# Will this change to a Trainium2 kernel pass its check?

The kernel runs 3 model parts in a row (switch, bloom560, glmedge) on the 8 cores of one Trainium2 chip. It is written with Tile and Bass and kept as a source tree under src/, which a build step joins into one file. The check builds it, runs it in the instruction-level simulator with the race detector on, and compares the outputs with a reference. The source before the change passes.

## The change

~~~diff
--- a/src/glmedge/mlp.py
+++ b/src/glmedge/mlp.py
@@ -52,6 +52,8 @@
     return ticks
 def down(k, hid):
     nc, a, pe = k.nc, k.a, k.pe
+    for n in range(2):
+        residual(k, n)
     for n, cols in enumerate(PIECES):
         out = a.bank(BANKS[n])[:, 0 : cols.stop - cols.start]
         for m in range(FT):
--- a/src/glmedge/sections.py
+++ b/src/glmedge/sections.py
@@ -6,7 +6,7 @@
 def feed(k):
     with section(
         k, "glm_mlp",
-        pe="ps w3g w3u x4n x4 hid3 wd3 ident",
+        pe="ps w3g w3u x4n x4 hid3 wd3 ident pick3 y1b_0 y1b_1",
         act="ps gate3 x4 zeros",
         dve="ps gate3 hid3",
     ):
@@ -23,7 +23,6 @@
     with section(k, "glm_sum", pe="ps same16 parts3_0 parts3_1 parts3_2 parts3_3 parts3_4 pick3 y1b_0 y1b_1", act="ps zeros", dve="ps"):
         touch(k, spare=6)
         for n in range(2):
-            mlp.residual(k, n)
             mlp.add_up(k, n)
         for n in range(2, 5):
             mlp.residual(k, n)
--- a/src/switch/attention.py
+++ b/src/switch/attention.py
@@ -12,7 +12,7 @@
         self.s, self.p, self.pt, self.nat, self.negm, self.rec, self.back = a.s1, a.p1, a.pt1, a.nat1, a.negm1, a.rec1, a.flip
         self.tokens, self.ones, self.ready = tokens, ones, ready
     def v(self, n):
-        self.v1[n] = qkv.values(self.k, n, qkv.project_v(self.k, n, self.tokens, range(4)), self.ones)
+        self.v1[n] = qkv.values(self.k, n, qkv.project_v(self.k, n, self.tokens, range(0 if n else 2, 4)), self.ones)
     def second_q(self):
         k = self.k
         tick = qkv.queries(k, 1, qkv.project(k, qkv.Q, 1, self.tokens), on_act=False)
--- a/src/switch/sections.py
+++ b/src/switch/sections.py
@@ -76,12 +76,13 @@
         for b in range(3):
             x.out(1, b)
         second_k = qkv.project(k, qkv.K, 1, x)
+        k.pool.wait(nc.tensor, got_w[qkv.V])
+        qkv.project_v(k, 0, x, range(2))
         k.pool.wait(nc.vector, first)
         own = qkv.own(k, 0, queries)
         keys.append(qkv.keys(k, 1, second_k, on_act=True))
         for ticket in got_b:
             nc.vector.wait_ge(*ticket)
-        k.pool.wait(nc.tensor, got_w[qkv.V])
         attention.Attention(k, x, ones, {0: [*keys, (k.dve, own)]}, late).run()
 def dispatch(k):
     a = k.a
~~~

## Review

The change moves residual of pieces 0 and 1 from the glm_sum section into down, and moves the first half of project_v ahead in the switch section. What do residual, down and add_up in src/glmedge/mlp.py write, and on which banks?

~~~text
$ cat -n src/glmedge/mlp.py | sed -n '1,80p'
1	from src.common.arena import BF
2	from src.common.columns import eight
3	from src.common.kernel import ACTF, ALU
4	from src.common.order import finished
5	from src.glmedge.config import FT, KT, PIECES
6	BANKS = (2, 7, 3, 4, 5)
7	class Fold:
8	    def __init__(self, k, w):
9	        self.k, self.w, self.ticks = k, w, {}
10	    def multiply(self, tiles=range(KT), on_dve=False):
11	        k, s, v, w = self.k, self.k.nc.scalar, self.k.nc.vector, self.w
12	        for t in tiles:
13	            x, g = w[:, 0, t, :], eight(k.a, "glmedge_g_m", t)
14	            self.ticks[t] = (k.dve, k.dve(v.tensor_scalar_mul(x, x, g))) if on_dve else (k.act, k.act(s.activation(x, x, ACTF.Copy, scale=g)))
15	    def add(self, tiles=range(KT), done=0):
16	        k, v, w = self.k, self.k.nc.vector, self.w
17	        for t in tiles:
18	            if t >= done:
19	                counter, tick = self.ticks[t]
20	                counter.wait(v, tick)
21	            last = v.scalar_tensor_tensor(w[:, 0, t, :], w[:, 1, t, :], eight(k.a, "glmedge_g_m", t, 1), w[:, 0, t, :], op0=ALU.mult, op1=ALU.add)
22	        k.dve(last)
23	def turn(k):
24	    nc, a, act = k.nc, k.a, k.act
25	    ticks = []
26	    for half, bank in enumerate((5, 6)):
27	        out = a.bank(bank, dtype=BF)[:, 0:512]
28	        for t in range(4):
29	            last = nc.tensor.transpose(out[:, 128 * t : 128 * t + 128], a.x4n[:, 4 * half + t :: KT], a.ident[:])
30	        k.pe.wait(nc.scalar, k.pe(last))
31	        ticks.append(act(nc.scalar.copy(a.x4[:, 4 * half : 4 * half + 4, :], out.rearrange("p (k r) -> p k r", k=4))))
32	    return ticks
33	def gate_up(k, turned):
34	    nc, a, pe, v, s, dve, act = k.nc, k.a, k.pe, k.nc.vector, k.nc.scalar, k.dve, k.act
35	    hid = a.hid3[:].rearrange("p m t -> p (m t)")
36	    ticks = []
37	    for i, w in enumerate((a.w3g, a.w3u)):
38	        for first, n in ((0, 4), (4, 2)):
39	            for m in range(first, first + n):
40	                out = a.bank(3 + 2 * i + first // 4)[:, 128 * (m % 4) : 128 * (m % 4) + 128]
41	                for t in range(KT):
42	                    act.wait(nc.tensor, turned[i or t // 4])
43	                    last = nc.tensor.matmul(out, w[:, 0, t, m::FT], a.x4[:, t, :], start=t == 0, stop=t == KT - 1)
44	            tick = pe(last)
45	            pe.wait(v if i else s, tick)
46	            lo, hi = 128 * first, 128 * (first + n)
47	            if i == 0:
48	                gate = act(s.activation(a.gate3[:, lo:hi], a.bank(3 + first // 4)[:, 0 : hi - lo], ACTF.Silu))
49	            else:
50	                act.wait(v, gate)
51	                ticks.append(dve(v.tensor_tensor(hid[:, lo:hi], a.gate3[:, lo:hi], a.bank(5 + first // 4)[:, 0 : hi - lo], op=ALU.mult)))
52	    return ticks
53	def down(k, hid):
54	    nc, a, pe = k.nc, k.a, k.pe
55	    for n, cols in enumerate(PIECES):
56	        out = a.bank(BANKS[n])[:, 0 : cols.stop - cols.start]
57	        for m in range(FT):
58	            k.dve.wait(nc.tensor, hid[m // 4])
59	            last = nc.tensor.matmul(out, a.hid3[:, m, :], a.wd3[:, m, cols], start=m == 0, stop=m == FT - 1)
60	        eng, c, copy = (nc.scalar, k.act, nc.scalar.copy) if n % 2 else (nc.vector, k.dve, nc.vector.tensor_copy)
61	        pe.wait(eng, pe(last))
62	        c(copy(getattr(a, f"part3_{n}")[:], out), by=2)
63	        finished(k, c, f"part3_{n}", before=1)
64	def rows(n):
65	    return slice(32 * (n // 2), 32 * (n // 2) + 16)
66	def pieces(k):
67	    return [(getattr(k.a, f"y2_{n}")[rows(n), :], cols) for n, cols in enumerate(PIECES)]
68	def total(k, n):
69	    return k.a.bank(n % 2)[rows(n), 0 : PIECES[n].stop - PIECES[n].start]
70	def residual(k, n):
71	    cols, y1b = slice(PIECES[n].start % 1024, (PIECES[n].stop - 1) % 1024 + 1), (k.a.y1b_0, k.a.y1b_1)
72	    k.nc.tensor.matmul(total(k, n), k.a.pick3[0:32, :], y1b[cols.start // 512][0:32, cols.start % 512 : (cols.stop - 1) % 512 + 1], start=True, stop=False)
73	def add_up(k, n):
74	    nc, a = k.nc, k.a
75	    tick = k.pe(nc.tensor.matmul(total(k, n), a.same16[:], getattr(a, f"parts3_{n}")[:], start=False, stop=True))
76	    eng, c, copy = (nc.scalar, k.act, nc.scalar.copy) if n % 2 else (nc.vector, k.dve, nc.vector.tensor_copy)
77	    k.pe.wait(eng, tick)
78	    c(copy(getattr(a, f"y2_{n}")[rows(n), :], total(k, n)), by=2)
79	    finished(k, c, f"y2_{n}", before=1)
~~~

residual opens matmul groups in bank 0 and bank 1 (lines 69 and 72) and add_up closes them. Down itself uses banks 2, 7, 3, 4 and 5. What stands between down and glm_sum in src/glmedge/sections.py?

~~~text
$ cat -n src/glmedge/sections.py | sed -n '1,70p'
1	from src.bloom560 import mlp as bloom_mlp
2	from src.bloom560.config import FT
3	from src.common.order import finished, section
4	from src.common.warm import touch
5	from src.glmedge import mlp
6	def feed(k):
7	    with section(
8	        k, "glm_mlp",
9	        pe="ps w3g w3u x4n x4 hid3 wd3 ident",
10	        act="ps gate3 x4 zeros",
11	        dve="ps gate3 hid3",
12	    ):
13	        touch(k, act="y2_1 y2_3", dve="y2_0 y2_2 y2_4", spare=None)
14	        finished(k, k.act, "y2_1", "y2_3")
15	        finished(k, k.dve, "y2_0", "y2_2", "y2_4")
16	        k.nc.scalar.preload_act_table_set("silu_and_others")
17	        turned = mlp.turn(k)
18	        bloom_mlp.down(k, 0, 1, range(10, FT))
19	        bloom_mlp.round_own(k, 1, bloom_mlp.add_partial(k, 1))
20	        finished(k, k.pe, "hid2", "pr_1", "wd2_2", "wd2_3")
21	        mlp.down(k, mlp.gate_up(k, turned))
22	def finish(k):
23	    with section(k, "glm_sum", pe="ps same16 parts3_0 parts3_1 parts3_2 parts3_3 parts3_4 pick3 y1b_0 y1b_1", act="ps zeros", dve="ps"):
24	        touch(k, spare=6)
25	        for n in range(2):
26	            mlp.residual(k, n)
27	            mlp.add_up(k, n)
28	        for n in range(2, 5):
29	            mlp.residual(k, n)
30	        for n in range(2, 5):
31	            mlp.add_up(k, n)
~~~

feed runs mlp.down last (line 21). In src/switch/sections.py, what stands ahead of the moved project_v and the moved wait on got_w?

~~~text
$ cat -n src/switch/sections.py | sed -n '1,80p'
1	from itertools import chain
2	from src.bloom560 import load as bloom_load
3	from src.bloom560 import prepare
4	from src.common import columns, constants
5	from src.common.norm import LN_EXP
6	from src.common.order import finished, section
7	from src.common.stream import landed, rest
8	from src.common.warm import touch, warm
9	from src.switch import attention, experts, front, load, outproj, qkv, route
10	def attend(k):
11	    nc, a = k.nc, k.a
12	    with section(
13	        k, "switch_attention",
14	        pe="ps ident zeros six x1all h1t w_raw qa1 qb1 k1 p1 pt1 v1 nat1 flip",
15	        act="ps x1all junk_s r1 colv h1t qf1 k1 v1 s1 negm1 p1 pt1 mix1b",
16	        dve="ps counti row16 colv x1all junk_v r1 h1t side k1 qf1 qa1 qb1 bias_a bias_b s1 negm1 pt1 rec1 nat1 mix1b",
17	        pool=constants.ALL + " w_raw six wext2 v1 got1a wo1",
18	    ):
19	        got_s = columns.load_sixes(k)
20	        nc.scalar.preload_act_table_set(LN_EXP)
21	        first = constants.begin(k)
22	        k.pool.wait(nc.tensor, first)
23	        warm(k, 3, 12)
24	        got_i = k.load_index()
25	        got_x = front.load_x(k, 0, 2) | front.load_x(k, 2, 2)
26	        got_w = qkv.load_w(k, qkv.K)
27	        got_x |= front.load_x(k, 4, 4)
28	        got_w |= qkv.load_w(k, qkv.Q, qkv.V)
29	        k.pid, k.pid_sp = k.find(nc.vector, got_i), k.find(nc.sync, got_i)
30	        k.half, k.half_sp = k.pid % 2, k.pid_sp % 2
31	        got_w = qkv.own_first(k, got_w, k.find(nc.gpsimd, got_i) % 2)
32	        x = front.Tokens(k, got_x)
33	        for i in range(4):
34	            x.square(i)
35	            if i % 2:
36	                x.rstd(i // 2)
37	        nc.tensor.wait_ge(*got_s)
38	        sixes = columns.turn_sixes(k, a.bank(1))
39	        for i in range(4):
40	            x.scale(i)
41	            if i % 2:
42	                x.turn(i // 2)
43	        gain = columns.copy_sixes(k, a.bank(1), sixes)
44	        warm(k, 3, 5)
45	        got_b = load.load_bias(k)
46	        load.load_out_projection(k)
47	        load.load_own_tokens(k)
48	        route.load_gates(k)
49	        load.load_expert(k, "gate")
50	        columns.load_rest(k)
51	        load.load_expert(k, "up")
52	        for engine in (nc.scalar, nc.vector):
53	            k.dve.wait(engine, gain)
54	        for b in (1, 0, 2):
55	            x.out(0, b)
56	        k.pool.wait(nc.tensor, got_w[qkv.K])
57	        first_k = qkv.project(k, qkv.K, 0, x)
58	        k.pool.wait(nc.tensor, got_w[qkv.Q])
59	        first_q = qkv.project(k, qkv.Q, 0, x)
60	        for i in range(4, 8):
61	            x.square(i)
62	        x.rstd(2)
63	        x.rstd(3)
64	        for i in range(4, 8):
65	            x.scale(i)
66	            if i % 2:
67	                x.turn(i // 2)
68	        k.dve.wait(nc.gpsimd, k.dve.n)
69	        ones = k.pool(nc.gpsimd.memset(a.v1[:, :, :, 64:65], 1.0))
70	        late = constants.build(k)
71	        k.pool.wait(nc.gpsimd, k.pool(nc.gpsimd.memset(a.got1a[:], 0.0)))
72	        k.pool.wait(nc.gpsimd, k.pool(nc.gpsimd.memset(a.wo1[64:128, 4:8, :], 0.0)))
73	        prepare.zero(k)
74	        keys = [qkv.keys(k, 0, first_k, on_act=True)]
75	        queries = qkv.queries(k, 0, first_q, on_act=True)
76	        for b in range(3):
77	            x.out(1, b)
78	        second_k = qkv.project(k, qkv.K, 1, x)
79	        k.pool.wait(nc.vector, first)
80	        own = qkv.own(k, 0, queries)
~~~

Lines 76 to 80 of the switch section place x.out(1, b) and the second K projection ahead of the moved V product. What banks, group starts and waits do project, project_v and values use in src/switch/qkv.py?

~~~text
$ cat -n src/switch/qkv.py | sed -n '1,80p'
1	import concourse.bass as bass
2	from src.common.kernel import ACTF
3	from src.switch.config import KT
4	Q, K, V = range(3)
5	def natural(half):
6	    return half.rearrange("p (i t q) -> p t q i", i=4, q=32)
7	def tiles(half, back=False):
8	    x = half.rearrange("p (t u) -> p t u", t=4)
9	    return (x[:, :, ::-1] if back else x).rearrange("p t (q i) -> p t q i", i=4)
10	def load_w(k, *names):
11	    a, ins = k.a, k.ins
12	    return {m: k.stream.load(a.w_raw, a.w_raw[:, m, :, :], ins[f"switch_w_{'qkv'[m]}"][:, :].rearrange("(p k) c -> p k c", p=128)) for m in names}
13	def own_first(k, got, half):
14	    g, w, ticks = k.nc.gpsimd, k.a.w_raw, {}
15	    for m in (K, Q, V):
16	        g.wait_ge(*got[m])
17	        ticks[m] = k.pool(g.tensor_copy(w[:, m, :, 0:64], w[:, m, :, bass.ds(half * 128, 64)]))
18	    return ticks
19	def heads(k, m, t):
20	    return k.a.w_raw[:, m, t, 0:128]
21	def project(k, m, n, tokens):
22	    nc, a = k.nc, k.a
23	    for t in range(KT):
24	        tokens.wait(nc.tensor, "out", n, t)
25	        last = nc.tensor.matmul(a.bank({Q: 6, K: 2}[m] + n), heads(k, m, t), a.h1t[:, t, 512 * n : 512 * n + 512], start=t == 0, stop=t == KT - 1)
26	    return k.pe(last)
27	def keys(k, n, projected, on_act):
28	    nc, out, in_ = k.nc, tiles(k.a.k1[:, 512 * n : 512 * n + 512]), natural(k.a.bank(2 + n))
29	    eng, c, copy = (nc.scalar, k.act, nc.scalar.copy) if on_act else (nc.vector, k.dve, nc.vector.tensor_copy)
30	    k.pe.wait(eng, projected)
31	    return c, c(copy(out, in_))
32	def queries(k, n, projected, on_act):
33	    nc, out, in_ = k.nc, tiles(k.a.qf1[:, 512 * n : 512 * n + 512], back=True), natural(k.a.bank(6 + n))
34	    eng, c = (nc.scalar, k.act) if on_act else (nc.vector, k.dve)
35	    k.pe.wait(eng, projected)
36	    return c, c(eng.activation(out, in_, ACTF.Copy, scale=0.125) if on_act else eng.tensor_scalar_mul(out, in_, 0.125))
37	def own(k, n, ready):
38	    cols = slice(512 * n, 512 * n + 512)
39	    ready[0].wait(k.nc.vector, ready[1])
40	    return k.dve(k.nc.vector.tensor_scalar_mul(k.a.qa1[:, cols], k.a.qf1[:, cols], k.a.side[:, 0:1]))
41	def shared(k):
42	    return k.dve(k.nc.vector.tensor_scalar_mul(k.a.qb1[:], k.a.qf1[:, bass.ds(k.half * 512, 512)], k.a.side[:, 1:2]))
43	VALUES = (4, 5)
44	def project_v(k, n, tokens, parts):
45	    nc, a = k.nc, k.a
46	    for i in parts:
47	        at = 512 * n + 128 * i
48	        for t in range(KT):
49	            tokens.wait(nc.tensor, "out", n, t)
50	            last = nc.tensor.matmul(a.bank(VALUES[n])[:, 128 * i : 128 * i + 128], a.h1t[:, t, at : at + 128], heads(k, V, t), start=t == 0, stop=t == KT - 1)
51	    return k.pe(last)
52	def values(k, n, projected, ones):
53	    a, s = k.a, k.nc.scalar
54	    k.pe.wait(s, projected)
55	    k.pool.wait(s, ones)
56	    return k.act(s.copy(a.v1[:, 4 * n : 4 * n + 4, :, 0:64], a.bank(VALUES[n]).rearrange("p (i h c) -> p i h c", i=4, h=2)))
~~~

The sections list tiles for each engine, and the body of feed makes finished calls at lines 14, 15 and 20. How do section and finished in src/common/order.py make the order for tiles such as ps, y1b_0 and pick3?

~~~text
$ cat -n src/common/order.py | sed -n '1,80p'
1	from contextlib import contextmanager
2	class Counter:
3	    def __init__(self, tc, name, engine):
4	        self.sem, self.engine, self.n = tc.alloc_semaphore(name), engine, 0
5	        self.seen = {}
6	    def __call__(self, ins, by=1):
7	        ins.then_inc(self.sem, by)
8	        self.n += by
9	        return self.n
10	    def wait(self, engine, tick):
11	        if tick > self.seen.get(engine, 0):
12	            engine.wait_ge(self.sem, tick)
13	            self.seen[engine] = tick
14	    def reset(self):
15	        self.n, self.seen = 0, {}
16	def finished(k, counter, *names, before=0):
17	    k.early.setdefault((counter.sem, counter.n - before), []).extend(getattr(k.a, x)[:] for x in names)
18	@contextmanager
19	def section(k, name, **uses):
20	    counters = dict(pe=k.pe, act=k.act, dve=k.dve, pool=k.pool)
21	    for c in counters.values():
22	        c.reset()
23	    k.stream.reset()
24	    k.early, done = {}, {}
25	    with k.tc.tile_critical(name=name, done=done):
26	        yield
27	        for which, names in uses.items():
28	            c = counters[which]
29	            assert c.n, (name, which)
30	            done.setdefault((c.sem, c.n), []).extend(getattr(k.a, x)[:] for x in names.split())
31	        for key, tensors in (*k.early.items(), *k.stream.done.items()):
32	            done.setdefault(key, []).extend(tensors)
~~~

The new entry in glm_mlp names pick3, y1b_0 and y1b_1 for the tensor engine. Where in src are these tiles and the part3 and parts3 tiles placed, written, read and finished?

~~~text
$ grep -rnE 'pick3|y1b|parts?3_' src
src/bloom560/sections.py:35:        pool="pick3 sum3",
src/bloom560/mlp.py:58:    k.dve(k.nc.vector.tensor_copy((k.a.y1b_0, k.a.y1b_1)[half][:], k.a.ps[:, lo:hi]), by=2)
src/bloom560/mlp.py:59:    finished(k, k.dve, f"y1b_{half}", before=1)
src/bloom560/plan.py:18:    **stack(A0 + 38_944, ("y1b_0", [512], BF), ("y1b_1", [512], BF), ("brow2", [2, 1024], BF), end=A0 + 45_088),
src/schedule.py:11:    y0, y1 = Rows(k, [a.y0b], k.outs[0]), Rows(k, [a.y1b_0, a.y1b_1], k.outs[1])
src/schedule.py:44:        parts = [(getattr(a, f"parts3_{n}")[:], getattr(a, f"part3_{n}")[:]) for n in range(len(glm_mlp.PIECES))]
src/glmedge/sections.py:23:    with section(k, "glm_sum", pe="ps same16 parts3_0 parts3_1 parts3_2 parts3_3 parts3_4 pick3 y1b_0 y1b_1", act="ps zeros", dve="ps"):
src/glmedge/mlp.py:62:        c(copy(getattr(a, f"part3_{n}")[:], out), by=2)
src/glmedge/mlp.py:63:        finished(k, c, f"part3_{n}", before=1)
src/glmedge/mlp.py:71:    cols, y1b = slice(PIECES[n].start % 1024, (PIECES[n].stop - 1) % 1024 + 1), (k.a.y1b_0, k.a.y1b_1)
src/glmedge/mlp.py:72:    k.nc.tensor.matmul(total(k, n), k.a.pick3[0:32, :], y1b[cols.start // 512][0:32, cols.start % 512 : (cols.stop - 1) % 512 + 1], start=True, stop=False)
src/glmedge/mlp.py:75:    tick = k.pe(nc.tensor.matmul(total(k, n), a.same16[:], getattr(a, f"parts3_{n}")[:], start=False, stop=True))
src/glmedge/front.py:10:    g.memset(a.pick3[:], 0.0)
src/glmedge/front.py:12:    ramp(a.pick3[:], -2, -1)
src/glmedge/plan.py:14:    **stack(A0 + 48_160, ("pick3", [16], BF), ("sum3", [64], BF)),
~~~

y1b_{half} is written by the vector engine at src/bloom560/mlp.py line 58, and feed calls round_own(k, 1, ...) inside glm_mlp, before the new residual. Which banks do add_partial and round_own use, and which tensor instruction waits for them?

~~~text
$ cat -n src/bloom560/mlp.py | sed -n '1,80p'
1	from src.bloom560.config import FT, KT
2	from src.bloom560.outproj import HALVES
3	from src.common.columns import turned
4	from src.common.kernel import ACTF
5	from src.common.order import finished
6	BANKS = ((None, 2, 7, 3), (4, 5, 6, 3))
7	def up(k, side, ready=None):
8	    nc, a, pe, act, s = k.nc, k.a, k.pe, k.act, k.nc.scalar
9	    x, ticks = (a.h3t, a.h3p)[side], []
10	    for g, number in enumerate(BANKS[side]):
11	        first = number is None
12	        out = [a.bank(3 + m)[:, 0:128] if first else a.bank(number)[:, 128 * m : 128 * m + 128] for m in range(4)]
13	        if (side, g) == (0, 3):
14	            act.wait(nc.tensor, ticks[0])
15	        steps = [(m, t) for m in range(4) for t in range(KT)]
16	        for m, t in sorted(steps, key=lambda step: step[1]) if first else steps:
17	            if first:
18	                ready[t][0].wait(nc.tensor, ready[t][1])
19	            w = getattr(a, f"wu2_{t // 2}")
20	            last = nc.tensor.matmul(out[m], w[:, t % 2, 512 * g + m : 512 * g + 512 : 4], x[:, t, :], start=t == 0, stop=t == KT - 1)
21	        pe.wait(s, pe(last))
22	        for m in range(4):
23	            last = s.activation(a.hid2[:, FT * side + 4 * g + m, :], out[m], ACTF.Gelu_apprx_tanh, bias=turned(a, "bloom560_b_up", 4 * m + g))
24	        ticks.append(act(last))
25	    return ticks
26	def down(k, side, half, tiles, ticks=None, start=False, stop=False):
27	    nc, a, (lo, hi) = k.nc, k.a, HALVES[half]
28	    out = a.bank((2, 7)[half]) if side else a.ps[:, lo:hi]
29	    for m in tiles:
30	        if ticks:
31	            k.act.wait(nc.tensor, ticks[m // 4])
32	        w = getattr(a, f"wd2_{m // 4}")
33	        last = nc.tensor.matmul(out, a.hid2[:, FT * side + m, :], w[:, m % 4, lo:hi], start=start and m == 0, stop=stop and m == FT - 1, skip_group_check=not side)
34	    return k.pe(last)
35	def pick_rows(k, side, ticks=None):
36	    v, a, picked, cols = k.nc.vector, k.a, [], slice(16 * side, 16 * side + 16)
37	    for i, tick in enumerate(ticks or [0]):
38	        n = 4 if ticks else FT
39	        k.act.wait(v, tick)
40	        picked.append(k.dve(v.tensor_copy(a.hr2[:, n * i : n * i + n, cols], a.hid2[:, FT * side + n * i : FT * side + n * i + n, 1:32:2])))
41	    return picked
42	def rows_down(k, picked):
43	    nc, a, done = k.nc, k.a, []
44	    for half, (lo, hi) in enumerate(HALVES):
45	        for m in range(FT):
46	            k.dve.wait(nc.tensor, picked[m // 4])
47	            out, w = a.bank(4 + half)[32 * (m % 4) : 32 * (m % 4) + 32, :], getattr(a, f"wd2_{m // 4}")
48	            last = nc.tensor.matmul(out, a.hr2[:, m, :], w[:, m % 4, lo:hi], start=m < 4, stop=m >= FT - 4)
49	        done.append(k.pe(last))
50	    return done
51	def round_partial(k, half, tick):
52	    k.pe.wait(k.nc.vector, tick)
53	    k.dve(k.nc.vector.tensor_copy((k.a.pp_0, k.a.pp_1)[half][:], k.a.bank((2, 7)[half])), by=2)
54	    finished(k, k.dve, f"pp_{half}", before=1)
55	def round_own(k, half, tick):
56	    lo, hi = HALVES[half]
57	    k.pe.wait(k.nc.vector, tick)
58	    k.dve(k.nc.vector.tensor_copy((k.a.y1b_0, k.a.y1b_1)[half][:], k.a.ps[:, lo:hi]), by=2)
59	    finished(k, k.dve, f"y1b_{half}", before=1)
60	def add_partial(k, half):
61	    lo, hi = HALVES[half]
62	    return k.pe(k.nc.tensor.matmul(k.a.ps[:, lo:hi], k.a.ident[:], (k.a.pr_0, k.a.pr_1)[half][:], start=False, stop=True, skip_group_check=True))
~~~

Not yet shown is which y1b half residual 0 and 1 read, as line 71 depends on PIECES. How are PIECES, FT and KT defined over the source?

~~~text
$ grep -rnE 'PIECES|FT =|KT =|FT, |x4n|"y2_' src
src/bloom560/config.py:2:KT, KIN, FT = D // 128, DIN // 128, F // 128
src/bloom560/mlp.py:1:from src.bloom560.config import FT, KT
src/switch/experts.py:3:from src.switch.config import FT, KT, SLOTS
src/switch/config.py:2:KT = D // 128
src/switch/config.py:3:FT = F // 128
src/switch/fallback.py:5:from src.switch.config import E, FT, KT
src/switch/fallback.py:43:        with k.tc.For_i(0, E, 1) as e, k.tc.For_i(0, FT, 1) as m:
src/schedule.py:28:        outs = [a.h3p[:], a.prq3[0:32, :], a.pr_0[:], a.x4n[:], a.pr_1[:]]
src/schedule.py:35:            to.send(a.x4n[:], a.z4[1:32:2, :], repeat="R j f -> S (R j) f")
src/schedule.py:44:        parts = [(getattr(a, f"parts3_{n}")[:], getattr(a, f"part3_{n}")[:]) for n in range(len(glm_mlp.PIECES))]
src/glmedge/config.py:2:KT, FT = R // 128, F // 128
src/glmedge/config.py:4:PIECES = (slice(0, 512), slice(512, 1024), slice(1024, 1536), slice(1536, 1792), slice(1792, 2048))
src/glmedge/sections.py:9:        pe="ps w3g w3u x4n x4 hid3 wd3 ident",
src/glmedge/sections.py:13:        touch(k, act="y2_1 y2_3", dve="y2_0 y2_2 y2_4", spare=None)
src/glmedge/sections.py:14:        finished(k, k.act, "y2_1", "y2_3")
src/glmedge/sections.py:15:        finished(k, k.dve, "y2_0", "y2_2", "y2_4")
src/glmedge/mlp.py:5:from src.glmedge.config import FT, KT, PIECES
src/glmedge/mlp.py:29:            last = nc.tensor.transpose(out[:, 128 * t : 128 * t + 128], a.x4n[:, 4 * half + t :: KT], a.ident[:])
src/glmedge/mlp.py:55:    for n, cols in enumerate(PIECES):
src/glmedge/mlp.py:67:    return [(getattr(k.a, f"y2_{n}")[rows(n), :], cols) for n, cols in enumerate(PIECES)]
src/glmedge/mlp.py:69:    return k.a.bank(n % 2)[rows(n), 0 : PIECES[n].stop - PIECES[n].start]
src/glmedge/mlp.py:71:    cols, y1b = slice(PIECES[n].start % 1024, (PIECES[n].stop - 1) % 1024 + 1), (k.a.y1b_0, k.a.y1b_1)
src/glmedge/mlp.py:78:    c(copy(getattr(a, f"y2_{n}")[rows(n), :], total(k, n)), by=2)
src/glmedge/mlp.py:79:    finished(k, c, f"y2_{n}", before=1)
src/glmedge/plan.py:2:from src.glmedge.config import PIECES
src/glmedge/plan.py:6:    **stack(A0 + 22_016, *((f"{name}_{n}", [p.stop - p.start], BF) for name in ("part3", "parts3") for n, p in enumerate(PIECES))),
src/glmedge/plan.py:10:    **stack(WU2 + 24_576, ("y2all", [2048], BF), *((f"y2_{n}", [p.stop - p.start], BF) for n, p in enumerate(PIECES))),
src/glmedge/plan.py:12:    **stack(A0 + 45_088, ("x4n", [1024], BF)),
~~~

PIECES in src/glmedge/config.py line 4 gives residual 0 the span 0 to 512, all columns of y1b_0, and residual 1 the span 512 to 1024, so it reads y1b_1, which round_own writes on the vector engine inside glm_mlp. Which banks do HALVES and bank() name?

~~~text
$ grep -rnE 'HALVES =|def bank|ps = |"ps"|\.ps\[|PSUM' src
src/bloom560/sections.py:90:        finished(k, k.act, "ps", "hid2", "cols", "part2", "pq3")
src/bloom560/sections.py:109:        finished(k, k.dve, "ps")
src/bloom560/sections.py:120:        finished(k, k.dve, "ps")
src/bloom560/mlp.py:15:        steps = [(m, t) for m in range(4) for t in range(KT)]
src/bloom560/mlp.py:28:    out = a.bank((2, 7)[half]) if side else a.ps[:, lo:hi]
src/bloom560/mlp.py:58:    k.dve(k.nc.vector.tensor_copy((k.a.y1b_0, k.a.y1b_1)[half][:], k.a.ps[:, lo:hi]), by=2)
src/bloom560/mlp.py:62:    return k.pe(k.nc.tensor.matmul(k.a.ps[:, lo:hi], k.a.ident[:], (k.a.pr_0, k.a.pr_1)[half][:], start=False, stop=True, skip_group_check=True))
src/bloom560/front.py:8:    v.bn_stats(out=a.st2[:, 0, :], in_=a.ps[:, 0:256])
src/bloom560/front.py:9:    two = dve(v.bn_stats(out=a.st2[:, 1, :], in_=a.ps[:, 256:512]))
src/bloom560/front.py:11:    three = act(s.copy(a.y0b[:, 512:768], a.ps[:, 512:768]))
src/bloom560/front.py:13:    rounded = act(s.copy(a.y0b[:, 0:512], a.ps[:, 0:512]))
src/bloom560/outproj.py:6:HALVES = ((0, 512), (512, 1024))
src/bloom560/outproj.py:8:    return k.nc.tensor.matmul(k.a.ps[:, lo : lo + 512], k.a.ones[0:1, :], k.a.brow2[0:1, i, lo : lo + 512], start=start, stop=False, skip_group_check=True)
src/bloom560/outproj.py:14:        nc.tensor.matmul(a.ps[:, lo:hi], a.ident[:], a.y0b[:, at : at + hi - lo], start=False, stop=False, skip_group_check=True)
src/bloom560/outproj.py:20:            last = nc.tensor.matmul(a.ps[:, lo:hi], a.got2[:, r, :], a.wo2[:, r, lo:hi], start=False, stop=r == 7, skip_group_check=True)
src/bloom560/outproj.py:28:        last = v.bn_stats(out=a.st2[:, i, :], in_=a.ps[:, lo:hi])
src/bloom560/outproj.py:35:    first = dve(v.tensor_scalar(a.z3[:, 0:512], a.ps[:, 0:512], a.mv2[:, 0:1], a.mv2[:, 1:2], op0=ALU.subtract, op1=ALU.mult))
src/bloom560/outproj.py:37:    second = act(s.activation(a.z3[:, 512:1024], a.ps[:, 512:1024], ACTF.Identity, bias=a.shift2[:], scale=a.mv2[:, 1:2]))
src/switch/fallback.py:27:        y = a.ps[:, 2048 + lo : 2048 + hi]
src/switch/fallback.py:36:            nc.tensor.matmul(a.ps[:, lo:hi], a.ident[:], a.fterm[:, i, lo:hi], start=False, stop=i == 1, skip_group_check=True)
src/switch/route.py:17:    nc, a, ps = k.nc, k.a, k.a.bank(7)
src/switch/route.py:23:    nc, a, v, dve, pe, ps = k.nc, k.a, k.nc.vector, k.dve, k.pe, k.a.bank(7)
src/switch/outproj.py:9:        k.nc.tensor.matmul(k.a.ps[:, lo:hi], k.a.ident[:], k.a.xo[:, lo:hi], start=True, stop=False)
src/switch/outproj.py:13:        k.nc.tensor.matmul(k.a.ps[:, lo:hi], k.a.got1a[:, r, :], k.a.wo1[:, r, lo:hi], start=False, stop=r == 7)
src/switch/outproj.py:20:            last = nc.tensor.matmul(a.ps[rows, lo:hi], a.got1b[64:128, r, :], a.wo1[64:128, r // 2, lo:hi], start=False, stop=r >= 6, skip_group_check=True)
src/switch/outproj.py:28:        squared = act(mean_square(nc, s, a.junk_s[:, lo:hi], a.ps[:, lo:hi], D, a.rr[:, i : i + 1]))
src/switch/outproj.py:39:    wide = dve(v.tensor_scalar_mul(a.h1[:, 0:512], a.ps[:, 0:512], a.rr[:, 0:1]))
src/switch/outproj.py:40:    act.wait(nc.tensor, act(s.activation(a.h1[:, 512:D], a.ps[:, 512:D], ACTF.Copy, scale=a.rr[:, 0:1])))
src/switch/outproj.py:45:            rows = a.ps[:, 1024 * (h + 1) + lo : 1024 * (h + 1) + hi]
src/switch/combine.py:7:            last = nc.tensor.matmul(a.ps[:, lo:hi], a.comb[:, h, :], a.back_in[:, h, lo:hi], start=False, stop=h == 1, skip_group_check=True)
src/common/arena.py:25:        self.ps = nc.alloc_psum_tensor("ps", [128, 4096], F32)
src/common/arena.py:31:    def bank(self, b, n=1, dtype=F32):
src/common/arena.py:32:        view = self.ps[:, 512 * b : 512 * (b + n)]
src/glmedge/sections.py:23:    with section(k, "glm_sum", pe="ps same16 parts3_0 parts3_1 parts3_2 parts3_3 parts3_4 pick3 y1b_0 y1b_1", act="ps zeros", dve="ps"):
src/glmedge/front.py:21:        last = v.tensor_copy(a.x3r[0:32, lo:hi], a.ps[0:32, lo:hi])
~~~

HALVES (src/bloom560/outproj.py line 6) and bank() (src/common/arena.py line 32) put Bloom's second half at ps columns 512 to 1023, which is bank 1, the same bank as residual 1. The Bloom half of y1b_1 is made in glm_mlp; y1b_0 has yet to be traced. Whether residual 0 is ordered after the vector write of y1b_0 depends on Bloom's feed section. What do the last sections of src/bloom560/sections.py run?

~~~text
$ cat -n src/bloom560/sections.py | sed -n '75,130p'
75	def neighbour(k):
76	    nc, v = k.nc, k.nc.vector
77	    with section(
78	        k, "bloom_neighbour",
79	        pe="ps h3p hid2 hr2 wu2_0 wu2_1 wu2_2 wu2_3 wd2_0 wd2_1 wd2_2 wd2_3",
80	        act="colv w3u",
81	        dve="ps colv w3g",
82	    ):
83	        gate, up = glm_mlp.Fold(k, k.a.w3g), glm_mlp.Fold(k, k.a.w3u)
84	        gate.multiply(on_dve=True)
85	        gate.add()
86	        mlp.pick_rows(k, 0)
87	        gelu = mlp.up(k, 1)
88	        nc.scalar.preload_act_table_set(LN_EXP)
89	        sums = glm_front.sum_rows(k, mlp.rows_down(k, mlp.pick_rows(k, 1, gelu)), lambda: mlp.down(k, 1, 0, range(4), gelu, start=True))
90	        finished(k, k.act, "ps", "hid2", "cols", "part2", "pq3")
91	        finished(k, k.dve, "pq3")
92	        up.multiply(range(2))
93	        glm_front.add_kept(k, sums)
94	        finished(k, k.dve, "part2", "x3r", "hid2", "hr2")
95	        mlp.round_partial(k, 0, mlp.down(k, 1, 0, range(4, FT), stop=True))
96	        mlp.down(k, 1, 1, range(3), start=True)
97	def rows(k):
98	    with section(
99	        k, "bloom_rows",
100	        pe="ps hid2 wd2_0 wd2_1 wd2_2 wd2_3",
101	        act="zeros colv w3u r3 gate3 y1r",
102	        dve="colv w3u x3r prq3 y1r r3",
103	    ):
104	        up = glm_mlp.Fold(k, k.a.w3u)
105	        glm_front.normalize(k)
106	        finished(k, k.dve, "z4")
107	        up.multiply(range(2, 8))
108	        mlp.round_partial(k, 1, mlp.down(k, 1, 1, range(3, FT), stop=True))
109	        finished(k, k.dve, "ps")
110	        up.add(range(2), done=2)
111	        mlp.down(k, 0, 0, range(EARLY, FT))
112	def feed(k):
113	    with section(
114	        k, "bloom_mlp",
115	        pe="ps ident hid2 pr_0 wd2_0 wd2_1 wd2_2",
116	        dve="w3u colv",
117	    ):
118	        rest(k, "z4")
119	        mlp.round_own(k, 0, mlp.add_partial(k, 0))
120	        finished(k, k.dve, "ps")
121	        glm_mlp.Fold(k, k.a.w3u).add(range(2, 8), done=8)
122	        mlp.down(k, 0, 1, range(10))
~~~

Line 58 of src/bloom560/mlp.py has a vector write without a printed tensor wait before the new residual. What do the pages say of critical sections and whether Tile adds semaphores between engines inside one?

~~~text
$ grep -rnE 'tile_critical|race detector|race condition' docs/trainium-docs/programming-models
(library or docs, not printed)
~~~

The Tile page (02-tile.md, line 118) says that between the instructions of one tile_critical body Tile puts in no waits. For the Switch part, project_v waits through tokens.wait for the "out" of half 0. What do Tokens.out, turn and wait in src/switch/front.py do, and which PSUM banks do they use?

~~~text
$ cat -n src/switch/front.py | sed -n '1,80p'
1	from src.common.arena import BF
2	from src.common.columns import six
3	from src.common.kernel import ACTF
4	from src.common.norm import mean_square
5	from src.switch.config import D, EPS, KT
6	TURNED = (0, 4, 5)
7	ON_ACT = (1, 3, 4, 5)
8	def load_x(k, first, n):
9	    half, i = first // 4, first % 4
10	    x = k.ins["switch_x"][512 * half : 512 * half + 512, :].rearrange("(p i) f -> p i f", i=4)
11	    return dict.fromkeys(range(first, first + n), k.stream.load(k.a.x1all, k.a.x1all[:, first : first + n, :], x[:, i : i + n, :]))
12	class Tokens:
13	    def __init__(self, k, got):
14	        self.k, self.got, self.ticks, self.squared = k, got, {}, {}
15	    def wait(self, engine, *key):
16	        counter, tick = self.ticks[key]
17	        counter.wait(engine, tick)
18	    def square(self, i):
19	        nc, a = self.k.nc, self.k.a
20	        eng, c, junk = (nc.scalar, self.k.act, a.junk_s) if i in ON_ACT else (nc.vector, self.k.dve, a.junk_v)
21	        eng.wait_ge(*self.got[i])
22	        if eng in self.squared:
23	            c.wait(eng, self.squared[eng])
24	        self.squared[eng] = c(mean_square(nc, eng, junk[:], a.x1all[:, i, :], D, a.r1[:, i : i + 1]))
25	        self.ticks["square", i] = c, self.squared[eng]
26	    def rstd(self, j):
27	        a, s, act = self.k.a, self.k.nc.scalar, self.k.act
28	        r = a.r1[:, 2 * j : 2 * j + 2]
29	        for i in (2 * j, 2 * j + 1):
30	            self.wait(s, "square", i)
31	        act.wait(s, act(s.activation(r, r, ACTF.Ln, bias=EPS)))
32	        self.ticks["rstd", j] = act, act(s.activation(r, r, ACTF.Exp, scale=-0.5))
33	    def scale(self, i):
34	        x, v = self.k.a.x1all[:, i, :], self.k.nc.vector
35	        self.wait(v, "rstd", i // 2)
36	        self.ticks["scale", i] = self.k.dve, self.k.dve(v.tensor_scalar_mul(x, x, self.k.a.r1[:, i : i + 1]))
37	    def turn(self, j):
38	        a, nc, n = self.k.a, self.k.nc, j // 2
39	        for i in (2 * j, 2 * j + 1):
40	            self.wait(nc.tensor, "scale", i)
41	        for c in range(KT):
42	            if j == 2:
43	                self.wait(nc.tensor, "out", 0, c | 1)
44	            for i in (2 * j, 2 * j + 1):
45	                at = 512 * (c % 2) + 128 * (i % 4)
46	                last = nc.tensor.transpose(a.bank(TURNED[c // 2], dtype=BF)[:, at : at + 128], a.x1all[:, i, c::KT], a.ident[:])
47	            if j % 2 and c % 2:
48	                self.ticks["turned", n, c // 2] = self.k.pe, self.k.pe(last)
49	    def out(self, n, b):
50	        a, nc = self.k.a, self.k.nc
51	        eng, counter = (nc.scalar, self.k.act) if b == 1 else (nc.vector, self.k.dve)
52	        self.wait(eng, "turned", n, b)
53	        for c in (2 * b, 2 * b + 1):
54	            out, in_, g = a.h1t[:, c, 512 * n : 512 * n + 512], a.bank(TURNED[b], dtype=BF)[:, 512 * (c % 2) :][:, 0:512], six(a, "switch_g_a", c)
55	            self.ticks["out", n, c] = counter, counter(eng.activation(out, in_, ACTF.Copy, scale=g) if b == 1 else eng.tensor_scalar_mul(out, in_, g))
~~~

Switch's out(1, 1) reads bank 4, but project (qkv.py line 24) waits for it. The open order is round_own(k, 1) against residual(k, 1). Does the check find an unordered pair there?

## Verdict

1. The change runs residual 0 and 1 at the start of mlp.down in glm_mlp, and the first two V products of half 0 before Attention.
2. Switch: project_v writes bank 4, from which out(1, 1) read on the scalar engine. project(K, 1) waits for each "out" of half 1 (qkv.py line 24) first. The wait for got_w[V] moves with the product. This is closed.
3. Residual 0 reads y1b_0 and writes bank 0. round_own(k, 0) is in the earlier section bloom_mlp, so Tile orders it at the section edge. This is closed.
4. Residual 1 (PIECES[1] is 512 to 1024) reads y1b_1 and writes rows 0 to 15 of bank 1. In the same glm_mlp body, round_own(k, 1) has the vector engine read ps[:, 512:1024], bank 1, and write y1b_1 (bloom560/mlp.py line 58).
5. Before, residual 1 stood in glm_sum, where Tile added the wait for y1b_1 and ps. Between two instructions of one body Tile adds none.
6. Now the tensor engine, after add_partial, waits in gate_up for turned ticks of the scalar engine, made before round_own. Its wait for hid[0] (line 58 of glmedge/mlp.py) follows the residuals. Nothing orders the pair, for y1b_1 or for bank 1, so the likely result is a data race.

Forecast: data race.

## The check

~~~text
tile_stack_switch_bloom560_glmedge.py: 40 modules, 1945 lines
E   concourse.bass_interp.WorkerRaceCondition: Worker process crashed during simulation: 1 (exit code 1), 2 (exit code 1), 3 (exit code 1), 4 (exit code 1), 5 (exit code 1), 6 (exit code 1), 7 (exit code 1), 8 (exit code 1)
E   Worker 1 raised bass_rust.RaceCondition: Single-core race (core 0)
E   READ(timed_kernel/y1b_1_219) without proper synchronization with prior op WRITE(timed_kernel/y1b_1_219) which is DVE instruction #281, but this READ is only synchronized with DVE instructions through #277.
E   Prior Instruction I-4591 : DVE TensorCopy out=[dt.bfloat16@timed_kernel/y1b_1_219_set:[[512, 128], [1, 512]]] in=[dt.float32@ps_set+512:[[4096, 128], [1, 512]]]  update:S[dve]+=2 layer=timed_kernel
E   Current Instruction I-4700 :  PE Matmult out=[dt.float32@ps_set+512:[[4096, 16], [1, 512]]] in=[dt.bfloat16@timed_kernel/y1b_1_219_set:[[512, 32], [1, 512]], dt.bfloat16@timed_kernel/pick3_262_set:[[16, 32], [1, 16]]] start_tensor_calc=True stop_tensor_calc=False tile_size=(32, 32) tile_position=(0, 0)  layer=timed_kernel
E   Prior WRITE AP: PhysicalAccessPattern(ap=[[512, 128], [1, 512]], offset=0, dtype=dt.bfloat16, dynamic_ap_info=None, memref='timed_kernel/y1b_1_219', memsetref='timed_kernel/y1b_1_219_set', shape_register=None, bass_ap=None)
E   Current READ AP: PhysicalAccessPattern(ap=[[512, 32], [1, 512]], offset=0, dtype=dt.bfloat16, dynamic_ap_info=None, memref='timed_kernel/y1b_1_219', memsetref='timed_kernel/y1b_1_219_set', shape_register=None, bass_ap=None)
E   Shadow view of prior WRITE:1890
E   Shadow view of current READ:1983
E   Prior Instruction Traceback:
E     File "test_sim_stack_switch_bloom560_glmedge.py", line 1161, in test_tile_stack_switch_bloom560_glmedge
E       _rtest()
E     File "test_sim_stack_switch_bloom560_glmedge.py", line 867, in test_tile_stack_switch_bloom560_glmedge
E       _ret = tile_stack_switch_bloom560_glmedge_kernel(tc, ins, outs)
E     File "src/main.py:32, in tile_stack_switch_bloom560_glmedge_kernel
E       schedule__run(k)
E     File "src/schedule.py:42, in schedule__run
E       glmedge_sections__feed(k)
E     File "src/glmedge/sections.py:19, in glmedge_sections__feed
E       bloom560_mlp__round_own(k, 1, bloom560_mlp__add_partial(k, 1))
E     File "src/bloom560/mlp.py:58, in bloom560_mlp__round_own
E       k.dve(k.nc.vector.tensor_copy((k.a.y1b_0, k.a.y1b_1)[half][:], k.a.ps[:, lo:hi]), by=2)
E   Current Instruction Traceback:
E     File "test_sim_stack_switch_bloom560_glmedge.py", line 1161, in test_tile_stack_switch_bloom560_glmedge
E       _rtest()
E     File "test_sim_stack_switch_bloom560_glmedge.py", line 867, in test_tile_stack_switch_bloom560_glmedge
E       _ret = tile_stack_switch_bloom560_glmedge_kernel(tc, ins, outs)
E     File "src/main.py:32, in tile_stack_switch_bloom560_glmedge_kernel
E       schedule__run(k)
E     File "src/schedule.py:42, in schedule__run
E       glmedge_sections__feed(k)
E     File "src/glmedge/sections.py:21, in glmedge_sections__feed
E       glmedge_mlp__down(k, glmedge_mlp__gate_up(k, turned))
E     File "src/glmedge/mlp.py:56, in glmedge_mlp__down
E       glmedge_mlp__residual(k, n)
E     File "src/glmedge/mlp.py:74, in glmedge_mlp__residual
E       k.nc.tensor.matmul(glmedge_mlp__total(k, n), k.a.pick3[0:32, :], y1b[cols.start // 512][0:32, cols.start % 512 : (cols.stop - 1) % 512 + 1], start=True, stop=False)
E   caused by RuntimeError: in instruction I-4700: OpDebugInfo(OpDebugInfoData { op_name: None, tensorizer_id: None, filename: Some("tile_stack_switch_bloom560_glmedge.py"), lineno: Some(1059), bass_funcname: Some("glmedge_mlp__residual"), kernel_name: Some("test_tile_stack_switch_bloom560_glmedge:timed_kernel"), 
E   (The other workers' errors are in this exception's `raised`, and on stderr.)
1 failed
~~~

## Finding the cause

The check answered with a race on y1b_1: the tensor read in residual is ordered after vector instruction #277 at most, while the write is #281. Is a tensor wait for the count that round_own(k, 1) leaves enough, with both residuals kept in glm_mlp ahead of the wait for hid?

The message names the vector TensorCopy I-4591 (round_own, src/bloom560/mlp.py line 58), which writes y1b_1 from ps column 512 on, and the tensor matmul I-4700 (residual, from src/glmedge/mlp.py line 56), which reads y1b_1 and writes bank 1. The write is vector instruction #281, and the read is ordered after #277 at most. Both now lie in the glm_mlp body, and Tile adds no wait between two instructions of one body. The tensor engine waits for turned ticks of the scalar engine in gate_up, and for hid[0] of the vector engine after the residuals. The new loop at the head of down set it off; in glm_sum the section edge had ordered the pair. A wait for round_own's count orders both y1b_1 and bank 1.

~~~diff
--- a/src/glmedge/mlp.py
+++ b/src/glmedge/mlp.py
@@ -50,8 +50,9 @@
                 act.wait(v, gate)
                 ticks.append(dve(v.tensor_tensor(hid[:, lo:hi], a.gate3[:, lo:hi], a.bank(5 + first // 4)[:, 0 : hi - lo], op=ALU.mult)))
     return ticks
-def down(k, hid):
+def down(k, hid, rounded):
     nc, a, pe = k.nc, k.a, k.pe
+    k.dve.wait(nc.tensor, rounded)
     for n in range(2):
         residual(k, n)
     for n, cols in enumerate(PIECES):
--- a/src/glmedge/sections.py
+++ b/src/glmedge/sections.py
@@ -17,8 +17,9 @@
         turned = mlp.turn(k)
         bloom_mlp.down(k, 0, 1, range(10, FT))
         bloom_mlp.round_own(k, 1, bloom_mlp.add_partial(k, 1))
+        rounded = k.dve.n
         finished(k, k.pe, "hid2", "pr_1", "wd2_2", "wd2_3")
-        mlp.down(k, mlp.gate_up(k, turned))
+        mlp.down(k, mlp.gate_up(k, turned), rounded)
 def finish(k):
     with section(k, "glm_sum", pe="ps same16 parts3_0 parts3_1 parts3_2 parts3_3 parts3_4 pick3 y1b_0 y1b_1", act="ps zeros", dve="ps"):
         touch(k, spare=6)
~~~

The check likely passes. The tensor engine waits for the full count after round_own(k, 1), so residual 1 reads a finished y1b_1 and overwrites bank 1 after its vector read. The vector engine can reach that count without the residuals, as its copy waits for add_partial, which stands ahead of them.

~~~text
tile_stack_switch_bloom560_glmedge.py: 40 modules, 1947 lines
Relative error of output 0 in the simulator: 4.141e-03
Relative error of output 1 in the simulator: 6.897e-03
Relative error of output 2 in the simulator: 7.866e-03
1 passed
~~~

The fix was run again with one part left out at a time (lines of the changed kernel):
- src/glmedge/mlp.py:53: needed; without it: E   TypeError: glmedge_mlp__down() takes 2 positional arguments but 3 were given
- src/glmedge/mlp.py:55: needed; without it: E   concourse.bass_interp.WorkerRaceCondition: Worker process crashed during simulation: 1 (exit code 1), 2 (exit code 1), 3 (exit code 1), 4 (exit code 1), 5 (exit code 1), 6 (exit code 1), 7 (exit c
- src/glmedge/sections.py:20: needed; without it: E   NameError: name 'rounded' is not defined
- src/glmedge/sections.py:21: needed; without it: E   TypeError: glmedge_mlp__down() missing 1 required positional argument: 'rounded'

## Why

In the changed kernel, residual(k, 1) runs at the head of down in src/glmedge/mlp.py, inside glm_mlp. Earlier in that section, round_own(k, 1) has the vector engine read bank 1 of ps and write y1b_1. The tensor matmul of residual reads y1b_1 and writes bank 1, with no wait for round_own's count before it. The check raised RaceCondition on y1b_1: the write was DVE instruction #281, the read was synchronized through #277. With a tensor wait for the count after round_own, the check passed; with that wait left out, it raised a race again. The wait covers bank 1 too, so the runs do not isolate bank 1. In these runs, residual 1 held in glm_sum, a later section than round_own's, and in glm_mlp behind a wait for round_own's count, but failed in glm_mlp without that wait.

Read before the verdict: src/glmedge/mlp.py:1-80, src/glmedge/sections.py:1-70, src/switch/sections.py:1-80, src/switch/qkv.py:1-80, src/common/order.py:1-80, src/bloom560/mlp.py:1-80, src/bloom560/sections.py:75-130, src/switch/front.py:1-80.
